# Will this change to a Trainium2 kernel pass its check?

The kernel runs 3 model parts in a row (tinystar, lstm, stablelm) on the 8 cores of one Trainium2 chip. It is written with Tile and Bass and kept as a source tree under src/, which a build step joins into one file. The check builds it, runs it in the instruction-level simulator with the race detector on, and compares the outputs with a reference. The source before the change passes.

## The change

~~~diff
--- a/src/duet.py
+++ b/src/duet.py
@@ -55,22 +55,22 @@
     def pieces(self):
         low, high = (0, 1), (2, 3)
         return (
-            (self.second_drive, self.pump(2), self.drive(1, low), self.turn(3)),
-            (self.drive(1, high), self.own_inputs, self.columns, self.pump(2), self.drive(2, low), self.turn(3)),
-            (self.product(0), self.first_rows, self.pump(2), self.drive(2, high), self.turned_rows(0), self.turn(2)),
-            (self.statistics, self.pump(2), self.drive(3, (0, 1, 2)), self.turn(2)),
-            (self.own_columns, self.pump(2), self.qkv(0), self.drive(3, (3,)), self.turn(2)),
-            (self.pump(2), self.qkv(1), self.product(1), self.rotate, self.turn(2)),
-            (self.queries, self.decode.prepare, self.pump(2), self.scores(0), self.turned_rows(1), self.scores(1), self.rows(0, 1),
+            (self.second_drive, self.pump(3), self.drive(1, low), self.turn(4)),
+            (self.drive(1, high), self.own_inputs, self.columns, self.pump(3), self.drive(2, low), self.turn(2)),
+            (self.product(0), self.first_rows, self.pump(2), self.drive(2, high), self.turned_rows(0), self.turn(4)),
+            (self.statistics, self.pump(3), self.drive(3, (0, 1, 2)), self.turn(2)),
+            (self.own_columns, self.pump(3), self.qkv(0), self.drive(3, (3,))),
+            (self.pump(3), self.qkv(1), self.product(1), self.rotate),
+            (self.queries, self.decode.prepare, self.scores(0), self.pump(3), self.turned_rows(1), self.scores(1), self.rows(0, 1),
              self.weigh(0), self.weigh(1)),
-            (self.pump(2), self.product(2), self.scores(2), self.spread(0), self.spread(1), self.scores(3), self.rows(2, 3), self.mixed(0),
-             self.weigh(2), self.weigh(3), self.mixed(1), self.turned_rows(2)),
+            (self.pump(4), self.scores(2), self.scores(3), self.rows(2, 3), self.spread(0), self.spread(1), self.weigh(2), self.weigh(3),
+             self.qkv(2), self.mixed(0), self.mixed(1), self.spread(2), self.spread(3)),
         )
     def sends(self):
         ls, sl, gather = self.ls, self.sl, self.exchange.gather
         rows = lambda i: lambda: self.outputs.rows(self.exchange, ls, i)
         tokens, store = lambda: self.outputs.tokens(self.exchange, ls), self.outputs
-        return ((), (), (lambda: gather(sl.x[:], ls.first[:]),), (), (rows(0),), (), (rows(1), lambda: store.store_rows(0)), (rows(2), tokens))
+        return ((), (), (lambda: gather(sl.x[:], ls.first[:]),), (), (rows(0),), (), (rows(1), lambda: store.store_rows(0)), (tokens,))
     def run(self, outputs):
         self.outputs = outputs
         lanes, arena, c, ls, sl = self.lanes, self.arena, self.c, self.ls, self.sl
@@ -87,10 +87,11 @@
                 with Section(lanes, "centre") as s:
                     heads.turned(s, arena, c, sl)
         self.mix()
-        outputs.rows(self.exchange, ls, 3)
-        outputs.store_tokens()
         for half in range(2):
             self.exchange.gather(sl.mixall[half][:].rearrange("p r u b -> p r (u b)"), sl.mixt[half][:].rearrange("p u b -> p (u b)"))
+        for i in range(2, 4):
+            outputs.rows(self.exchange, ls, i)
+        outputs.store_tokens()
         for i in range(1, 4):
             outputs.store_rows(i)
         with Section(lanes, "warm") as s:
@@ -105,21 +106,19 @@
     def mix(self):
         d = self.decode
         with Section(self.lanes, "mix") as s:
-            self.stream.pump(s, len(self.stream.loads) - self.stream.sent)
             d.take(s, 0)
             d.take(s, 1)
-            self.product(3)(s)
             d.new_weights(s, 0)
-            d.spread(s, 2)
-            self.qkv(2)(s)
             d.finish(s, 0)
-            d.spread(s, 3)
             d.mix(s, 2)
             d.mix(s, 3)
-            self.turned_rows(3)(s)
+            self.product(2)(s)
             d.new_weights(s, 1)
             d.take(s, 2)
             d.take(s, 3)
             d.finish(s, 1)
+            self.turned_rows(2)(s)
+            self.product(3)(s)
+            self.turned_rows(3)(s)
             s.sp.wait(s.dve, s.dve.n)
 
--- a/src/lstm/cell.py
+++ b/src/lstm/cell.py
@@ -26,7 +26,7 @@
         for k in range(KT):
             last = nc.tensor.matmul(gate(arena, i, t, q), lhsT=p.w_back[:, k, q * P:(q + 1) * P], rhs=state[:, k, :],
                                     start=i + t == 0 and q in (IN, OUT) and k == 0, stop=k == KT - 1, skip_group_check=True)
-            if (q, k) in ((IN, 0), (CELL, KT - 1), (OUT, KT - 1)):
+            if q >= CELL and k == KT - 1:
                 counts.append(s.pe.mark(last))
     s.done(s.pe, p.w_back, arena.pairs[i % 2])
     s.give(p.w_back.name, s.pe)
--- a/src/lstm/steps.py
+++ b/src/lstm/steps.py
@@ -11,20 +11,16 @@
             warm(s, arena, 4, c.ident[:], p.w_back[:, 0, :], 8)
             s.done(s.pe, c.ident)
             cell.drive(s, arena, c, p, 0, (0, 1, 2), (0,))
-            first = most = s.pe.n
+            most = s.pe.n
             cell.drive(s, arena, c, p, 0, (3,), (0,))
             ready = s.pe.n
             s.done(s.pe, state)
         else:
             state = p.state[(n - 1) // 2]
-            first, most, ready = cell.back(s, arena, p, i, t, state[:, (n - 1) % 2])
+            most, ready = cell.back(s, arena, p, i, t, state[:, (n - 1) % 2])
             s.hand(s.pe, state)
         cell.advance(s, arena, p, i, t, most, ready)
-        if n:
-            s.early(s.sp, p.send[1 - t])
-            s.done(s.pe, p.send[1 - t])
-        else:
-            s.sp.wait(s.pe, first)
+        s.sp.wait(s.dve, s.dve.n)
         for piece in pieces:
             piece(s)
     exchange.gather(p.state[i][:, t], p.send[t][:])
--- a/src/schedule.py
+++ b/src/schedule.py
@@ -33,7 +33,7 @@
         for load in loads:
             load.over(slots[slot])
     return [*first, *second[:3], w_back, w_in, h0a, h0b, b_in, w_own, *second[3:], c0, b_row, *keys[:12], *w_q, *w_k, *keys[12:],
-            *values[:10], *w_v, *values[10:], *w_o]
+            *values[:8], *w_v, *values[8:], *w_o]
 def run(tc, ins, outs):
     nc = tc.nc
     arena, lanes = Arena(nc), Lanes(tc, DMAS)
--- a/src/tinystar/layers.py
+++ b/src/tinystar/layers.py
@@ -14,5 +14,5 @@
         if l == 0:
             ffn.run(lanes, arena, c, p, l, stream, exchange, (1, 2, 1))
         else:
-            ffn.run(lanes, arena, c, p, l, stream, exchange, (2, 2, 0), y, tail, lambda s: keys.turn(s, 12))
+            ffn.run(lanes, arena, c, p, l, stream, exchange, (2, 2, 0), y, tail, lambda s: keys.turn(s, 14))
 
~~~

## Review

The diff reorders pieces, sends and mix in src/duet.py, and drops pump-all from mix together with the wait on p.send in src/lstm/steps.py. Which pieces run at which step, and what do drive, turn, pump, product and turned_rows call in src/duet.py before the change?

~~~text
$ cat -n src/duet.py | sed -n '1,80p'
1	from src.common import norm
2	from src.common.order import Section
3	from src.common.types import Act
4	from src.common.warm import warm
5	from src.lstm import cell, project, start, steps
6	from src.stablelm import attend, heads, load, output
7	class Duet:
8	    def __init__(self, lanes, arena, c, ls, sl, keys, stream, exchange, ins, vectors):
9	        self.lanes, self.arena, self.c, self.ls, self.sl, self.stream, self.exchange = lanes, arena, c, ls, sl, stream, exchange
10	        self.keys, self.decode = keys, attend.Decode(lanes.nc, arena, c, sl)
11	        self.own, self.vectors, self.ins = lanes.dma(), vectors, ins
12	    def turn(self, n):
13	        return lambda s: self.keys.turn(s, n)
14	    def pump(self, n):
15	        return lambda s: self.stream.pump(s, n)
16	    def drive(self, i, quarters, step=(0, 1)):
17	        return lambda s: cell.drive(s, self.arena, self.c, self.ls, i, quarters, step)
18	    def second_drive(self, s):
19	        self.drive(0, range(4), (1,))(s)
20	    def columns(self, s):
21	        load.columns(s, self.arena, self.c, self.sl, 4)
22	    def warm(self, n):
23	        def piece(s):
24	            warm(s, self.arena, 5, self.c.ident[:], self.ls.w_back[:, 0, :], n)
25	            s.done(s.pe, self.c.ident)
26	        return piece
27	    def own_inputs(self, s):
28	        project.own_columns(s, self.c, self.ls, s.dve)
29	    def product(self, i):
30	        return lambda s: project.product(s, self.arena, self.c, self.ls, i, 7)
31	    def turned_rows(self, i):
32	        return lambda s: project.turned(s, self.arena, self.c, self.ls, i, 7)
33	    def first_rows(self, s):
34	        project.first_rows(s, self.arena, self.c, self.ls, 6)
35	    def statistics(self, s):
36	        heads.statistics(s, self.sl)
37	    def own_columns(self, s):
38	        load.own_input(s, self.c, self.sl, self.own)
39	    def qkv(self, part):
40	        return lambda s: heads.project(s, self.arena, self.c, self.sl, part)
41	    def rotate(self, s):
42	        heads.rotate(s, self.sl)
43	    def queries(self, s):
44	        heads.spread(s, self.arena, self.c, self.sl, self.decode)
45	    def scores(self, g):
46	        return lambda s: self.decode.scores(s, g)
47	    def rows(self, *groups):
48	        return lambda s: self.decode.rows(s, *groups)
49	    def weigh(self, g):
50	        return lambda s: self.decode.weigh(s, g)
51	    def spread(self, g):
52	        return lambda s: self.decode.spread(s, g)
53	    def mixed(self, g):
54	        return lambda s: self.decode.mix(s, g)
55	    def pieces(self):
56	        low, high = (0, 1), (2, 3)
57	        return (
58	            (self.second_drive, self.pump(2), self.drive(1, low), self.turn(3)),
59	            (self.drive(1, high), self.own_inputs, self.columns, self.pump(2), self.drive(2, low), self.turn(3)),
60	            (self.product(0), self.first_rows, self.pump(2), self.drive(2, high), self.turned_rows(0), self.turn(2)),
61	            (self.statistics, self.pump(2), self.drive(3, (0, 1, 2)), self.turn(2)),
62	            (self.own_columns, self.pump(2), self.qkv(0), self.drive(3, (3,)), self.turn(2)),
63	            (self.pump(2), self.qkv(1), self.product(1), self.rotate, self.turn(2)),
64	            (self.queries, self.decode.prepare, self.pump(2), self.scores(0), self.turned_rows(1), self.scores(1), self.rows(0, 1),
65	             self.weigh(0), self.weigh(1)),
66	            (self.pump(2), self.product(2), self.scores(2), self.spread(0), self.spread(1), self.scores(3), self.rows(2, 3), self.mixed(0),
67	             self.weigh(2), self.weigh(3), self.mixed(1), self.turned_rows(2)),
68	        )
69	    def sends(self):
70	        ls, sl, gather = self.ls, self.sl, self.exchange.gather
71	        rows = lambda i: lambda: self.outputs.rows(self.exchange, ls, i)
72	        tokens, store = lambda: self.outputs.tokens(self.exchange, ls), self.outputs
73	        return ((), (), (lambda: gather(sl.x[:], ls.first[:]),), (), (rows(0),), (), (rows(1), lambda: store.store_rows(0)), (rows(2), tokens))
74	    def run(self, outputs):
75	        self.outputs = outputs
76	        lanes, arena, c, ls, sl = self.lanes, self.arena, self.c, self.ls, self.sl
77	        start.send_inputs(ls, self.exchange)
78	        with Section(lanes, "start_state") as s:
79	            start.start_state(s, arena, c, ls)
80	            c.table(s, Act.Exp)
~~~

Lines 58 to 67 show eight steps; turn and pump stand in lines 12 to 15, qkv is heads.project and scores, spread, weigh are in attend. Steps.py drops first and the early wait, cell.back drops the (IN, 0) mark. What do cell.back, cell.advance and cell.drive in src/lstm/cell.py do with the counts and the state?

~~~text
$ cat -n src/lstm/cell.py | sed -n '1,80p'
1	from src.common.types import P, Act, Alu
2	from src.lstm.config import CELL, FORGET, FT, IN, KT, OUT, SEQS
3	def gate(arena, i, t, q, n=1):
4	    bank = t if q < OUT else 1 - t
5	    return arena.bank(2 * (i % 2) + bank)[:, q * SEQS:(q + n) * SEQS]
6	def fold(s, p):
7	    both = p.w_in[:, 0:2, :]
8	    s.dve.mark(s.lanes.nc.vector.tensor_tensor(both, both, p.w_in[:, FT:KT, :], Alu.add))
9	    s.hand(s.dve, p.w_in)
10	def drive(s, arena, c, p, i, quarters, steps=(0, 1)):
11	    nc = s.lanes.nc
12	    s.claim(s.pe, ("gates", i % 2))
13	    opens = lambda q, t: i > 0 and (q == IN if len(steps) == 2 else t == 0 and q in (IN, OUT))
14	    for q in quarters:
15	        for t in steps:
16	            out = gate(arena, i, t, q)
17	            for k in range(FT):
18	                nc.tensor.matmul(out, lhsT=p.w_in[:, k, q * P:(q + 1) * P], rhs=p.inputs(2 * i + t, k), start=opens(q, t) and k == 0, stop=False,
19	                                 skip_group_check=True)
20	            last = nc.tensor.matmul(out, lhsT=p.b_in[:, q * P:(q + 1) * P], rhs=c.ones[:, 0:SEQS], start=False, stop=False, skip_group_check=True)
21	    s.pe.mark(last)
22	    s.done(s.pe, p.w_in, p.b_in, *(p.xt[min(2 * i + t, 1)] for t in steps), c.ones, arena.pairs[i % 2])
23	def back(s, arena, p, i, t, state):
24	    nc, counts = s.lanes.nc, []
25	    for q in range(4):
26	        for k in range(KT):
27	            last = nc.tensor.matmul(gate(arena, i, t, q), lhsT=p.w_back[:, k, q * P:(q + 1) * P], rhs=state[:, k, :],
28	                                    start=i + t == 0 and q in (IN, OUT) and k == 0, stop=k == KT - 1, skip_group_check=True)
29	            if (q, k) in ((IN, 0), (CELL, KT - 1), (OUT, KT - 1)):
30	                counts.append(s.pe.mark(last))
31	    s.done(s.pe, p.w_back, arena.pairs[i % 2])
32	    s.give(p.w_back.name, s.pe)
33	    return counts
34	def advance(s, arena, p, i, t, most, ready):
35	    nc = s.lanes.nc
36	    old, new = p.cell[t], p.cell[1 - t]
37	    flat = p.gate[:].rearrange("p q b -> p (q b)")
38	    s.act.wait(s.pe, most)
39	    half = s.act.mark(nc.scalar.activation(flat[:, 0:CELL * SEQS], gate(arena, i, t, IN, 2), Act.Tanh, scale=0.5))
40	    tan = s.act.mark(nc.scalar.activation(p.gate[:, CELL, :], gate(arena, i, t, CELL), Act.Tanh))
41	    s.dve.wait(s.act, half)
42	    s.dve.mark(nc.vector.scalar_tensor_tensor(p.prod[:, 1, :], p.gate[:, FORGET, :], 1.0, old[:], Alu.add, Alu.mult))
43	    s.dve.wait(s.act, tan)
44	    s.dve.mark(nc.vector.scalar_tensor_tensor(p.prod[:, 0, :], p.gate[:, IN, :], 1.0, p.gate[:, CELL, :], Alu.add, Alu.mult))
45	    s.dve.wait_self()
46	    n = s.dve.mark(nc.vector.tensor_tensor(p.prod[:, 1, :], p.prod[:, 0, :], p.prod[:, 1, :], Alu.add))
47	    s.act.wait(s.pe, ready)
48	    out = s.act.mark(nc.scalar.activation(p.gate[:, OUT, :], gate(arena, i, t, OUT), Act.Tanh, scale=0.5))
49	    s.give(("gates", i % 2), s.act, out)
50	    s.done(s.act, arena.pairs[i % 2])
51	    s.act.wait(s.dve, n)
52	    n = s.act.mark(nc.scalar.activation(p.prod[:, 0, :], p.prod[:, 1, :], Act.Tanh, scale=0.5))
53	    s.dve.wait_self()
54	    s.dve.mark(nc.vector.tensor_scalar(new[:], p.prod[:, 1, :], 0.5, None, Alu.mult))
55	    s.dve.wait(s.act, out)
56	    s.dve.mark(nc.vector.tensor_scalar(p.gate[:, OUT, :], p.gate[:, OUT, :], 0.5, 0.5, Alu.mult, Alu.add))
57	    s.dve.wait(s.act, n)
58	    s.dve.wait_self()
59	    s.hand(s.act, p.gate, p.prod)
60	    s.dve.mark(nc.vector.tensor_tensor(p.send[t][:], p.gate[:, OUT, :], p.prod[:, 0, :], Alu.mult))
61	    s.hand(s.dve, p.send[t])
62	    s.hand(s.dve, p.gate, p.prod, *p.cell, skip=1)
~~~

Line 60 of src/lstm/cell.py has DVE write p.send[t]; line 29 marks three points, and advance takes most and ready at lines 38 and 47. The diff replaces the guard on p.send[1 - t] by a wait on s.dve.n. Which order do lines of src/lstm/steps.py give the pieces and the gather against those writes?

~~~text
$ cat -n src/lstm/steps.py | sed -n '1,40p'
1	from src.common.order import Section
2	from src.common.warm import warm
3	from src.lstm import cell
4	def run(lanes, arena, c, p, n, exchange, pieces, after):
5	    i, t = divmod(n, 2)
6	    with Section(lanes, f"step{n}") as s:
7	        s.early(s.pe, arena.pairs[i % 2])
8	        if n == 0:
9	            state = p.h0t
10	            cell.back(s, arena, p, 0, 0, state)
11	            warm(s, arena, 4, c.ident[:], p.w_back[:, 0, :], 8)
12	            s.done(s.pe, c.ident)
13	            cell.drive(s, arena, c, p, 0, (0, 1, 2), (0,))
14	            first = most = s.pe.n
15	            cell.drive(s, arena, c, p, 0, (3,), (0,))
16	            ready = s.pe.n
17	            s.done(s.pe, state)
18	        else:
19	            state = p.state[(n - 1) // 2]
20	            first, most, ready = cell.back(s, arena, p, i, t, state[:, (n - 1) % 2])
21	            s.hand(s.pe, state)
22	        cell.advance(s, arena, p, i, t, most, ready)
23	        if n:
24	            s.early(s.sp, p.send[1 - t])
25	            s.done(s.pe, p.send[1 - t])
26	        else:
27	            s.sp.wait(s.pe, first)
28	        for piece in pieces:
29	            piece(s)
30	    exchange.gather(p.state[i][:, t], p.send[t][:])
31	    for piece in after:
32	        piece()
~~~

Line 61 of src/lstm/cell.py hands p.send[t] over after the DVE write, and lines 12 to 15 of src/duet.py call keys.turn and stream.pump. Which lines of src define claim, take, turn and pump, and name mixt and mixall?

~~~text
$ grep -rnE 'def (early|done|hand|give|claim|take|turn|turned|pump|gather|product|prepare|over|wait|mark|rows|store_rows|tokens|store_tokens|bank)\(|\.send\b|mixt|mixall|pairs' src
src/duet.py:12:    def turn(self, n):
src/duet.py:14:    def pump(self, n):
src/duet.py:29:    def product(self, i):
src/duet.py:47:    def rows(self, *groups):
src/duet.py:93:            self.exchange.gather(sl.mixall[half][:].rearrange("p r u b -> p r (u b)"), sl.mixt[half][:].rearrange("p u b -> p (u b)"))
src/outputs.py:11:    def tokens(self, exchange, ls):
src/outputs.py:13:    def rows(self, exchange, ls, i):
src/outputs.py:15:    def store_tokens(self):
src/outputs.py:18:    def store_rows(self, i):
src/tinystar/start.py:27:    s.done(s.act, p.maskt, arena.pairs[3])
src/tinystar/start.py:28:    s.done(s.pe, arena.pairs[3])
src/tinystar/start.py:49:        s.done(s.pe, arena.pairs[2], c.ident)
src/tinystar/start.py:50:        s.done(s.dve, arena.pairs[2])
src/tinystar/start.py:64:        s.done(s.pe, arena.pairs[2], c.ident)
src/tinystar/start.py:65:        s.done(s.dve, arena.pairs[2])
src/tinystar/project.py:29:    s.done(s.dve, arena.pairs[0])
src/tinystar/project.py:30:    s.done(s.pe, p.wkv[l], arena.pairs[0])
src/tinystar/project.py:47:            s.done(lane, arena.pairs[1 + n // 2])
src/tinystar/project.py:49:    s.done(s.pe, p.ht, *arena.pairs[1:])
src/tinystar/ffn.py:29:    s.done(s.dve, arena.pairs[1])
src/tinystar/ffn.py:64:    pairs = arena.pairs
src/tinystar/ffn.py:72:        s.done(s.pe, p.mix, p.rows[l], c.ones, pairs[1], c.ident)
src/tinystar/ffn.py:80:        s.done(s.dve, p.mv, p.rstd, p.xn, p.vec[l], *p.x, pairs[3])
src/tinystar/ffn.py:81:        s.done(s.act, p.vec[l], pairs[3], c.spark, c.minus_half)
src/tinystar/ffn.py:82:        s.done(s.pe, p.xn, c.ident, pairs[3], ups[0])
src/tinystar/ffn.py:93:        s.done(s.pe, p.ht, p.htx[l], *downs, p.hid, p.rows[l], c.ones, *pairs)
src/tinystar/ffn.py:94:        s.done(s.act, p.vec[l], pairs[0], pairs[2], pairs[3])
src/tinystar/ffn.py:95:        s.done(s.dve, pairs[3])
src/tinystar/ffn.py:110:        s.done(s.pe, p.hid, p.partx, p.rows[l], pairs[1], c.ident, c.ones)
src/tinystar/attend.py:16:    def claim(self, *banks):
src/tinystar/attend.py:66:    def turn(self, g, unit):
src/tinystar/attend.py:124:        s, p, (b01, b23, b45, b67) = self.s, self.p, self.arena.pairs
src/schedule.py:48:    buffers = [*(t[:] for t in (*ts.kvall, *ts.htx, ts.partx, *ls.xt, *ls.state, sl.x, *sl.mixall, *sl.y2all)), *outputs.buffers()]
src/common/norm.py:20:def turn(s, c, bank, ps, tiles, ready):
src/common/warm.py:7:        s.done(s.pe, arena.pairs[bank // 2])
src/common/moves.py:2:def turn(s, c, out, tiles, rows=slice(0, P)):
src/common/arena.py:15:    def take(self, name, shape, dtype):
src/common/arena.py:28:        self.pairs = [nc.alloc_psum_tensor(f"banks{2 * i}{2 * i + 1}", [P, 1024], F32) for i in range(4)]
src/common/arena.py:34:    def bank(self, i, n=1):
src/common/arena.py:36:        return self.pairs[i // 2][:, first:first + 512 * n]
(102 lines in all)
~~~

Steps.py line 30 gathers p.send[t] into p.state[i][:, t]; lines 24 and 25 guard p.send[1 - t], the buffer of the step before, and the change drops both. Line 1 imports Section from src/common/order.py. What do early, done, hand, give, claim and the waits of that file do?

~~~text
$ cat -n src/common/order.py | sed -n '1,80p'
1	class Lane:
2	    def __init__(self, engine, sem):
3	        self.engine, self.sem, self.n, self.seen = engine, sem, 0, {}
4	    def mark(self, inst, by=1):
5	        inst.then_inc(self.sem, by)
6	        self.n += by
7	        return self.n
8	    def wait(self, other, n):
9	        if n > self.seen.get(other, 0):
10	            self.engine.wait_ge(other.sem, n)
11	            self.seen[other] = n
12	    def wait_self(self):
13	        self.wait(self, self.n)
14	class Lanes:
15	    def __init__(self, tc, dmas):
16	        nc = tc.nc
17	        self.tc, self.nc = tc, nc
18	        self.spare = [tc.alloc_semaphore(f"dma{i}") for i in range(dmas)]
19	        self.pe = Lane(nc.tensor, tc.alloc_semaphore("lane_pe"))
20	        self.act = Lane(nc.scalar, tc.alloc_semaphore("lane_act"))
21	        self.dve = Lane(nc.vector, tc.alloc_semaphore("lane_dve"))
22	        self.pool = Lane(nc.gpsimd, tc.alloc_semaphore("lane_pool"))
23	        self.sp = Lane(nc.sync, None)
24	        self.dmas = []
25	    def dma(self):
26	        lane = Lane(None, self.spare.pop(0))
27	        self.dmas.append(lane)
28	        return lane
29	class Section:
30	    def __init__(self, lanes, name):
31	        self.lanes, self.name, self.keys, self.credits, self.arrivals = lanes, name, {}, {}, {}
32	        self.ends, self.hands, self.banks = {}, [], {}
33	        self.pe, self.act, self.dve, self.pool, self.sp = lanes.pe, lanes.act, lanes.dve, lanes.pool, lanes.sp
34	    def _all(self):
35	        return [self.pe, self.act, self.dve, self.pool, self.sp, *self.lanes.dmas]
36	    def __enter__(self):
37	        for lane in self._all():
38	            lane.n, lane.seen = 0, {}
39	        self.guard = self.lanes.tc.tile_critical(name=self.name, done=self.keys)
40	        self.guard.__enter__()
41	        return self
42	    def done(self, lane, *tensors):
43	        self.banks.update({(lane, t.name): (lane.n, t) for t in tensors if t.name.startswith("banks")})
44	        self.ends.setdefault(lane, {}).update((t.name, t) for t in tensors if not t.name.startswith("banks"))
45	    def hand(self, lane, *tensors, skip=0):
46	        self.hands.append((lane, lane.n + skip, tensors))
47	    def alone(self, c, lane, *tensors):
48	        self.hand(lane, *tensors)
49	        lane.mark(lane.engine.copy(c.spark[:], c.minus_half[:]) if lane is self.act else lane.engine.engine_nop())
50	    def early(self, lane, *tensors):
51	        lane.engine.clobber_nop([lane.engine.lower_ap(t[:]) for t in tensors])
52	    def give(self, what, lane, n=None):
53	        self.credits.setdefault(what, []).append((lane, lane.n if n is None else n))
54	    def claim(self, lane, *what):
55	        for one in what:
56	            for other, n in self.credits.pop(one, ()):
57	                lane.wait(other, n)
58	    def arrived(self, lane, tensor):
59	        for dma, n in self.arrivals.get(tensor.name, ()):
60	            lane.wait(dma, n)
61	    def load(self, lane, out, in_, *tensors, engine=None, run=None):
62	        cap = {"max_dma_last_dim": run} if run else {}
63	        n = lane.mark((engine or self.lanes.nc.sync).dma_start(out=out, in_=in_, **cap), 16)
64	        if tensors:
65	            self.done(lane, *tensors)
66	        return n
67	    def __exit__(self, *args):
68	        if args[0] is None:
69	            for (lane, _), (n, bank) in self.banks.items():
70	                self.keys.setdefault((lane.sem, n), []).append(bank[:])
71	            for lane, n, tensors in self.hands:
72	                self.keys.setdefault((lane.sem, min(n, lane.n)), []).extend(t[:] for t in tensors)
73	            for lane in self._all():
74	                if lane.n:
75	                    self.keys.setdefault((lane.sem, lane.n), []).extend(t[:] for t in self.ends.get(lane, {}).values())
76	        return self.guard.__exit__(*args)
~~~

In src/common/order.py, early is a clobber on the lane, done and hand record the count that releases a tensor, and claim waits for given counts; the lines do not show whether the lost p.send guard mattered. Duet.product and turned_rows, moved in mix, call src/lstm/project.py: which memory and credits do they write and claim?

~~~text
$ cat -n src/lstm/project.py | sed -n '1,60p'
1	import concourse.bass as bass
2	from src.common import moves
3	from src.common.types import P, Alu
4	from src.lstm.config import AHEAD, FT, KT, PER, SEQS
5	def own_columns(s, c, p, lane):
6	    for i, n in enumerate(AHEAD):
7	        src = p.xt[i][:].rearrange("p r (n f b) -> p n f r b", f=FT, b=PER)[:, :, bass.ds(c.pid % FT, 1)]
8	        out = p.xown[:, i:i + n, :].rearrange("p n (f r b) -> p n f r b", f=1, r=8)
9	        lane.mark((s.lanes.nc.scalar.copy if lane is s.act else s.lanes.nc.vector.tensor_copy)(out, src))
10	    s.done(lane, p.xown, *p.xt)
11	def product(s, arena, c, p, i, bank):
12	    nc = s.lanes.nc
13	    ps = arena.bank(bank)[:, 0:2 * SEQS]
14	    s.claim(s.pe, bank)
15	    for k in range(KT):
16	        last = nc.tensor.matmul(ps, lhsT=p.w_own[:, k, :], rhs=p.state[i][:, :, k, :], start=k == 0, stop=k == KT - 1)
17	    s.dve.wait(s.pe, s.pe.mark(last))
18	    by_core = lambda t: t.rearrange("p (r b) -> p r b", r=8)
19	    for t in range(2):
20	        out, x = p.yt[:, t, :].rearrange("p (b r) -> p r b", r=8), by_core(p.xown[:, 2 * i + t, :])
21	        last = nc.vector.scalar_tensor_tensor(out, by_core(ps[:, t * SEQS:(t + 1) * SEQS]), p.b_own[:, 0:1], x, Alu.add, Alu.add)
22	    n = s.dve.mark(last)
23	    s.give(bank, s.dve)
24	    s.give("yt", s.dve, n)
25	    s.done(s.pe, p.w_own, p.state[i], arena.pairs[bank // 2])
26	    s.done(s.dve, p.yt, p.b_own, p.xown, arena.pairs[bank // 2])
27	def turned(s, arena, c, p, i, bank):
28	    ps = arena.bank16(bank)[0:SEQS, 0:2 * P]
29	    s.claim(s.pe, bank, "yt")
30	    n = moves.turn(s, c, ps, [p.yt[:, t, :] for t in range(2)])
31	    s.give(bank, s.act, moves.copy_after(s, s.act, p.y1[i][:].rearrange("p t u -> p (t u)"), ps, (s.pe, n)))
32	    s.done(s.pe, p.yt, c.ident, arena.pairs[bank // 2])
33	    s.hand(s.act, p.y1[i])
34	    s.done(s.act, arena.pairs[bank // 2])
35	def first_rows(s, arena, c, p, bank):
36	    ps = arena.bank16(bank)[:, 0:P]
37	    s.claim(s.pe, bank, "yt")
38	    n = moves.turn(s, c, ps, [p.yt[:].rearrange("p t b -> p (t b)")[:, 0:P]])
39	    s.give(bank, s.dve, moves.copy_after(s, s.dve, p.first[:], ps, (s.pe, n)))
40	    s.done(s.pe, p.yt)
41	    s.hand(s.dve, p.first)
~~~

Lines 17 and 29 to 31 of src/lstm/project.py order the reads and writes of p.yt and bank 7, with claim and give per section. Between product(2) and turned_rows(2) the changed mix runs take, new_weights and finish. Line 6 of src/duet.py names attend: which banks and tiles do its spread, mix, take, new_weights and finish use?

~~~text
$ cat -n src/stablelm/attend.py | sed -n '62,141p'
62	        s.done(s.dve, p.stat, pair)
63	        s.done(s.act, p.stat, p.weights, pair)
64	    def spread(self, s, g):
65	        nc, p = self.nc, self.p
66	        col = lambda i: p.stat[:, i, g:g + 1]
67	        self.follow(s, s.dve, "weighed", g)
68	        s.dve.mark(nc.vector.tensor_tensor(col(4), col(3), col(2), Alu.add))
69	        s.dve.wait_self()
70	        s.dve.mark(nc.vector.reciprocal(col(4), col(4)))
71	        s.dve.wait_self()
72	        s.dve.mark(nc.vector.tensor_scalar(p.weights[:, g, :], p.weights[:, g, :], col(4), None, Alu.mult))
73	        s.dve.mark(nc.vector.tensor_tensor(col(5), col(2), col(4), Alu.mult))
74	        s.dve.wait_self()
75	        s.dve.mark(nc.vector.transpose(p.back[:, g, :], p.weights[:, g, :]))
76	        s.dve.wait_self()
77	        src = p.back[:, g, :].rearrange("p (r s b) -> p r s b", r=2, s=2)
78	        out = p.px[g][:].rearrange("p r (h s) b -> p h r s b", s=2)
79	        s.act.wait(s.dve, s.dve.n)
80	        self.follow(s, s.act, "cleared")
81	        for h in range(HEADS):
82	            rows = slice(h * PER, (h + 1) * PER)
83	            moves.copy(s, s.dve if h < 2 else s.act, out[rows, h], src[rows])
84	        for lane in (s.act, s.dve):
85	            self.note(s, lane, "spread", g)
86	            s.done(lane, p.stat, p.weights, p.back, p.px[g])
87	    def mix(self, s, g):
88	        nc, p, bank = self.nc, self.p, MIX[g]
89	        s.claim(s.pe, bank)
90	        self.follow(s, s.pe, "spread", g)
91	        ps = self.arena.bank(bank)[:, 0:8 * PER]
92	        for b in range(g * PER, (g + 1) * PER):
93	            values, at = p.values[b // CHUNK], b % PER * 8
94	            s.arrived(s.pe, values)
95	            for pair in range(2):
96	                last = nc.tensor.matmul(ps[:, at:at + 8], lhsT=values[:, b % CHUNK, pair * P:(pair + 1) * P], rhs=p.px[g][:, pair, :, b % PER],
97	                                        start=at == 0 and pair == 0, stop=b % PER == PER - 1 and pair == 1, skip_group_check=True)
98	        s.pe.mark(last)
99	        self.note(s, s.pe, "mixed", g)
100	        s.done(s.pe, p.px[g], self.arena.pairs[bank // 2], *p.values[PARTS * g:PARTS * (g + 1)])
101	    def take(self, s, g):
102	        p, pair = self.p, self.arena.pairs[MIX[g] // 2]
103	        src = self.arena.bank(MIX[g])[:, 0:8 * PER].rearrange("p (b h s) -> p s h b", h=HEADS, s=2)
104	        for t, lane in enumerate((s.act, s.dve)):
105	            rows = slice(t * E, (t + 1) * E)
106	            self.follow(s, lane, "mixed", g)
107	            moves.copy(s, lane, p.m1[rows, :, g * PER:(g + 1) * PER], src[rows, t])
108	            self.note(s, lane, "taken", g)
109	            s.give(MIX[g], lane)
110	            s.done(lane, p.m1, pair)
111	    def new_weights(self, s, half):
112	        rows = slice(half * 64, half * 64 + 64)
113	        for g in (2 * half, 2 * half + 1):
114	            self.follow(s, s.dve, "spread", g)
115	        s.dve.wait_self()
116	        s.claim(s.pe, 6)
117	        s.give(6, s.dve, regroup(s, self.p, self.arena.bank(6), self.p.stat[:, 5, :], self.p.stat[:, 6, :], half, rows))
118	    def finish(self, s, half):
119	        nc, p = self.nc, self.p
120	        rows = slice(half * 64, half * 64 + 64)
121	        for g in (2 * half, 2 * half + 1):
122	            self.follow(s, s.pe, "taken", g)
123	        s.claim(s.pe, 2 + half)
124	        ps = self.arena.bank(2 + half)[rows, 0:OWN]
125	        for h in range(HEADS):
126	            last = nc.tensor.matmul(ps[:, h * E:(h + 1) * E], lhsT=p.m1[:, h, rows], rhs=p.stack[:], start=h == 0, stop=h == 3, skip_group_check=True)
127	        n = s.pe.mark(last)
128	        heads = lambda t: t.rearrange("p (h e) -> p h e", e=E)
129	        new = heads(p.qkv[rows, 2 * OWN:])
130	        s.claim(s.dve, "qkv")
131	        s.dve.wait_self()
132	        s.dve.mark(nc.vector.tensor_tensor(heads(p.mix32[rows, :]), new, p.stat[rows, 6, :].unsqueeze(2).to_broadcast([64, HEADS, E]), Alu.mult))
133	        s.dve.wait_self()
134	        s.dve.wait(s.pe, n)
135	        n = s.dve.mark(nc.vector.tensor_tensor(p.mixb[rows, :], p.mix32[rows, :], ps, Alu.add))
136	        s.claim(s.pe, 7)
137	        s.pe.wait(s.dve, n)
138	        out = self.arena.bank16(7)[:, 0:P]
139	        n = moves.turn(s, self.c, out, [p.mixb[rows, u * P:(u + 1) * P] for u in range(2)], rows)
140	        s.give(7, s.dve, moves.copy_after(s, s.dve, p.mixt[half][:].rearrange("p u b -> p (u b)"), out, (s.pe, n)))
141	        s.done(s.pe, p.m1, p.stack, p.mixb, self.c.ident, self.arena.pairs[1], self.arena.pairs[3])
~~~

attend.py lines 64 to 141 show finish claiming bank 7 and copying into p.mixt, mix reading p.values and p.px, spread writing p.px. The possible hazards are bank or byte sharing of px, mixt and yt, values or weights not loaded by pump, and credits lost in mix. Where does src/stablelm/plan.py place the px, mixt and qkv of these lines?

~~~text
$ cat -n src/stablelm/plan.py | sed -n '1,75p'
1	from src.common.types import BF16, F32, P
2	from src.stablelm.config import BATCH, CHUNK, GROUPS, HALF, HEADS, KT, OWN, PER, ROT, RUN
3	KB = 1024
4	VALUES = (("ring", 45 * KB), ("ring", 18 * KB), ("ring", 27 * KB), ("ring", 36 * KB), ("raw", 0), ("ring", 0), ("keys", 0), ("keys", 8 * KB))
5	class Plan:
6	    def __init__(self, arena):
7	        const = arena.region("const", skip=14 * KB + 512)
8	        self.rows = const.take("sl_rows", [2 * KT, P], BF16)
9	        self.vec = const.take("sl_vec", [P, 2 * KT], F32)
10	        self.bias = const.take("sl_bias", [P, 3 * OWN], BF16)
11	        self.cs16 = const.take("sl_cs16", [P, 4, ROT], BF16)
12	        self.cs = const.take("sl_cs", [P, 4, ROT], F32)
13	        self.stack = const.take("sl_stack", [P, OWN // HEADS], BF16)
14	        self.place = const.take("sl_place", [P, PER], F32)
15	        self.quarter = const.take("sl_quarter", [P, GROUPS], F32)
16	        self.w = [arena.region("ring", skip=skip * KB).take(f"sl_w{n}", [P, KT, OWN], BF16) for n, skip in (("q", 0), ("k", 9), ("v", 54))]
17	        self.w_o = arena.region("ring", skip=9 * KB).take("sl_w_o", [P, KT, OWN], BF16)
18	        keys = arena.region("keys")
19	        self.keys = [keys.take(f"sl_k{i}", [P, CHUNK, P, 2], BF16) for i in range(BATCH // CHUNK)]
20	        keys = arena.region("keys", skip=P)
21	        self.raw = [keys.take(f"sl_raw{i}", [P, CHUNK, RUN], BF16) for i in range(BATCH // CHUNK)]
22	        places = [(name, skip + at) for name, skip in VALUES for at in (0, 4 * KB)]
23	        self.values = [arena.region(name, skip=skip).take(f"sl_v{i}", [P, CHUNK, RUN], BF16) for i, (name, skip) in enumerate(places)]
24	        early = arena.region("act")
25	        self.x = early.take("sl_x", [P, 8, P], BF16)
26	        self.xown = early.take("sl_xown", [P, OWN], BF16)
27	        self.st = early.take("sl_st", [P, 2, 6], F32)
28	        self.mv = early.take("sl_mv", [P, 2], F32)
29	        self.rstd = early.take("sl_rstd", [P, 1], F32)
30	        self.stat = early.take("sl_stat", [P, 8, GROUPS], F32)
31	        self.ht = arena.region("act", skip=26112).take("sl_ht", [P, KT, P], BF16)
32	        early = arena.region("act", skip=26112 + 4 * KB)
33	        self.qkv = early.take("sl_qkv", [P, 3 * OWN], F32)
34	        self.rot = early.take("sl_rot", [P, 2, 8 * 2 * ROT], F32)
35	        self.qd = early.take("sl_qd", [P, OWN], BF16)
36	        self.qx = early.take("sl_qx", [P, 2, HEADS, BATCH], BF16)
37	        assert early.at <= arena.region("act", skip=36 * KB).at
38	        late = arena.region("act", skip=8 * KB)
39	        self.y2all = [late.take(f"sl_y2all{i}", [P, 8, OWN], BF16) for i in range(2)]
40	        self.xn = arena.region("act", skip=43904).take("sl_xn", [P, HALF], BF16)
41	        dead = arena.region("const", skip=2 * KB)
42	        self.scores = dead.take("sl_scores", [P, GROUPS, P], F32)
43	        self.back = dead.take("sl_back", [P, GROUPS, P], BF16)
44	        self.weights = dead.take("sl_weights", [P, GROUPS, P], BF16)
45	        self.px = [dead.take(f"sl_px{g}", [P, 2, 8, PER], BF16) for g in range(GROUPS)]
46	        self.conv = dead.take("sl_conv", [P, 2, P], F32)
47	        assert dead.at <= arena.region("const", skip=11 * KB).at
48	        late = arena.region("act", skip=16 * KB)
49	        self.m1 = late.take("sl_m1", [P, HEADS, P], BF16)
50	        self.mix32 = late.take("sl_mix32", [P, OWN], F32)
51	        self.mixb = late.take("sl_mixb", [P, OWN], BF16)
52	        self.mixt = [late.take(f"sl_mixt{i}", [P, 2, P // 2], BF16) for i in range(2)]
53	        self.y2 = [late.take(f"sl_y2{i}", [P, OWN], BF16) for i in range(2)]
54	        late = arena.region("act", skip=3 * KB)
55	        self.mixall = [late.take(f"sl_mixall{i}", [P, 8, 2, P // 2], BF16) for i in range(2)]
~~~

Plan.py lines 48 to 53 place sl_m1, sl_mix32, sl_mixb, sl_mixt from offset 16 KB of region act, where other plans may also lie. The changed mix runs finish(0), which writes mix32, mixb and mixt, before product(2) and product(3), which read xown and state. Where does src/lstm/plan.py place xown, yt, state, first, y1 and send?

~~~text
$ cat -n src/lstm/plan.py | sed -n '1,60p'
1	from src.common.types import BF16, F32, P
2	from src.lstm.config import AHEAD, FT, HID, KT, PER, SEQS, STEPS
3	class Plan:
4	    def inputs(self, n, k):
5	        src = self.xt[0] if n == 0 else self.xt[1]
6	        return src[:].rearrange("p r (n f b) -> p n f r b", f=FT, b=PER)[:, max(n - 1, 0), k]
7	    def __init__(self, arena):
8	        early = arena.region("act", skip=3072)
9	        self.xt = [early.take(f"ls_xt{i}", [P, 8, n * FT * PER], BF16) for i, n in enumerate(AHEAD)]
10	        act = arena.region("act", skip=12 * 1024)
11	        self.state = [act.take(f"ls_state{i}", [P, 2, KT, SEQS], BF16) for i in range(4)]
12	        h0t = act.at
13	        self.h0t = act.take("ls_h0t", [P, KT, SEQS], BF16)
14	        self.xown = arena.place("ls_xown", [P, STEPS, SEQS], BF16, h0t)
15	        act = arena.region("act", skip=36 * 1024)
16	        self.send = [act.take(f"ls_send{i}", [P, SEQS], BF16) for i in range(2)]
17	        self.cell = [act.take(f"ls_cell{i}", [P, SEQS], F32) for i in range(2)]
18	        self.gate = act.take("ls_gate", [P, 4, SEQS], F32)
19	        self.prod = act.take("ls_prod", [P, 2, SEQS], F32)
20	        self.xsend = act.take("ls_xsend", [P, STEPS, FT, PER], BF16)
21	        self.yt = act.take("ls_yt", [P, 2, SEQS], BF16)
22	        self.y1 = [act.take(f"ls_y1{i}", [SEQS, 2, P], BF16) for i in range(4)]
23	        self.y0 = arena.region("act", skip=46080).take("y0", [P, FT * P], BF16)
24	        const = arena.region("const", skip=11 * 1024)
25	        self.w_own = const.take("ls_w_own", [P, KT, P], BF16)
26	        self.b_in = const.take("ls_b_in", [P, 4 * P], BF16)
27	        self.b_own = const.take("ls_b_own", [P, 1], F32)
28	        raw = arena.region("raw")
29	        self.w_in = raw.take("ls_w_in", [P, KT, 4 * P], BF16)
30	        self.w_back = raw.take("ls_w_back", [P, KT, 4 * P], BF16)
31	        keys = arena.region("keys", skip=60 * 1024 + P)
32	        self.h0 = [keys.take(f"ls_h0{i}", [SEQS, HID // 2], BF16) for i in range(2)]
33	        late = arena.region("ring", skip=62 * 1024)
34	        self.c0 = late.take("ls_c0", [SEQS, P], BF16)
35	        self.b_row = late.take("ls_b_row", [1, P], BF16)
36	        self.first = late.take("ls_first", [P, P], BF16)
~~~

lstm/plan.py lines 10 to 14 place ls_state0 to 3 consecutively from 12 KB of act, then xown; sl_m1 begins at 16 KB. Whether product(2) would read bytes that take(0) and finish(0) overwrote depends on sizes. Which values do KT, SEQS, HEADS and OWN have, and where is pump defined and called?

~~~text
$ grep -rnE '^[A-Z0-9_, ]*\b(SEQS|KT|HID|HEADS|OWN|MIX|PER|GROUPS)\b[A-Z0-9_, ]* = |pump\(|def (region|place|take)\(|class Stream|claims? =|"(act|ring|const|raw|keys)":|FEATURES? =' src
src/duet.py:14:    def pump(self, n):
src/duet.py:15:        return lambda s: self.stream.pump(s, n)
src/duet.py:58:            (self.second_drive, self.pump(2), self.drive(1, low), self.turn(3)),
src/duet.py:59:            (self.drive(1, high), self.own_inputs, self.columns, self.pump(2), self.drive(2, low), self.turn(3)),
src/duet.py:60:            (self.product(0), self.first_rows, self.pump(2), self.drive(2, high), self.turned_rows(0), self.turn(2)),
src/duet.py:61:            (self.statistics, self.pump(2), self.drive(3, (0, 1, 2)), self.turn(2)),
src/duet.py:62:            (self.own_columns, self.pump(2), self.qkv(0), self.drive(3, (3,)), self.turn(2)),
src/duet.py:63:            (self.pump(2), self.qkv(1), self.product(1), self.rotate, self.turn(2)),
src/duet.py:64:            (self.queries, self.decode.prepare, self.pump(2), self.scores(0), self.turned_rows(1), self.scores(1), self.rows(0, 1),
src/duet.py:66:            (self.pump(2), self.product(2), self.scores(2), self.spread(0), self.spread(1), self.scores(3), self.rows(2, 3), self.mixed(0),
src/duet.py:108:            self.stream.pump(s, len(self.stream.loads) - self.stream.sent)
src/tinystar/config.py:2:TOKENS, D, HEADS, E, FFN = 1024, 768, 12, 64, 3072
src/tinystar/config.py:3:KT = D // 128
src/tinystar/config.py:11:GROUPS, PER = 3, 4
src/tinystar/start.py:37:        stream.pump(s, 2)
src/tinystar/project.py:66:        stream.pump(s, loads)
src/tinystar/ffn.py:71:        stream.pump(s, loads[0])
src/tinystar/ffn.py:96:        stream.pump(s, loads[1])
src/tinystar/ffn.py:109:        stream.pump(s, loads[2])
src/tinystar/attend.py:133:        stream.pump(s, loads)
src/common/arena.py:5:    "const": (0, 17 * KB),
src/common/arena.py:6:    "act": (17 * KB, 47616),
src/common/arena.py:7:    "ring": (17 * KB + 47616, 63 * KB),
src/common/arena.py:8:    "raw": (80 * KB + 47616, 16 * KB),
src/common/arena.py:9:    "keys": (96 * KB + 47616, 64 * KB + 128),
src/common/arena.py:15:    def take(self, name, shape, dtype):
src/common/arena.py:29:    def place(self, name, shape, dtype, at):
src/common/arena.py:31:    def region(self, name, skip=0):
src/common/stream.py:26:    def take(self):
src/common/stream.py:29:class Stream:
src/common/stream.py:36:    def pump(self, s, n=1):
src/common/types.py:6:GROUPS = [list(range(CORES))]
src/lstm/config.py:1:STEPS, SEQS, HID = 8, 96, 1024
src/lstm/config.py:2:KT = HID // 128
src/lstm/config.py:4:FIRST_I, PER = 32, 12
src/build.py:181:    def place(name):
src/stablelm/config.py:1:BATCH, D, HEADS, E, PAST = 128, 2048, 4, 64, 128
src/stablelm/config.py:3:KT = D // 128
src/stablelm/config.py:4:OWN = HEADS * E
src/stablelm/config.py:6:GROUPS, PER = 4, 32
(41 lines in all)
~~~

SEQS is 96 and KT 8, so each ls_state takes 2*8*96*2 = 3072 bytes: state2 lies at 18432 to 21504 of act, and sl_mixb starts at 16384+1024+1024 = 18432. Finish(0) therefore overwrites state2 before product(2). What do docs say of a read of bytes that another tensor has overwritten?

~~~text
$ grep -rnE 'another tensor|other tensor|stale|uninitiali[sz]ed|unwritten|never written|overwritten' docs
(library or docs, not printed)
~~~

The grep over src placed pump at src/common/stream.py line 36, and the diff removes the pump of the remaining loads from mix. How does pump issue and order a load, and may the SP queue block on a reader in the same section?

~~~text
$ cat -n src/common/stream.py | sed -n '1,60p'
1	RING = 10
2	RUN, LONG = 512, 1536
3	def split(out, in_, n):
4	    return [(out[:, i:i + n], in_[:, i:i + n]) for i in range(0, out.shape[1], n)]
5	class Load:
6	    def __init__(self, tensor, *copies, run=None):
7	        self.tensor, self.copies, self.names, self.run = tensor, copies, [tensor.name], run
8	    def over(self, *tensors):
9	        self.names += [t.name for t in tensors]
10	        return self
11	class Slots:
12	    def __init__(self, tensors):
13	        self.tensors, self.put, self.got = tensors, 0, 0
14	    def free(self, s, *tensors):
15	        s.hand(s.pe, *tensors)
16	        for t in tensors:
17	            s.give(t.name, s.pe)
18	    def load(self, view, run=RUN):
19	        self.put += 1
20	        t = self.tensors[(self.put - 1) % len(self.tensors)]
21	        return Load(t, *split(t[:], view, 1 if run == RUN else 2), run=run)
22	    def halves(self, low, high, run=RUN):
23	        load, n = self.load(low), 1 if run == RUN else 2
24	        half = load.tensor.shape[0] // 2
25	        return Load(load.tensor, *split(load.tensor[0:half], low, n), *split(load.tensor[half:], high, n), run=run)
26	    def take(self):
27	        self.got += 1
28	        return self.tensors[(self.got - 1) % len(self.tensors)]
29	class Stream:
30	    def __init__(self, lanes):
31	        self.lanes = lanes
32	        self.rings = [lanes.dma() for i in range(RING)]
33	        self.loads, self.sent = [], 0
34	    def add(self, loads):
35	        self.loads += loads
36	    def pump(self, s, n=1):
37	        for load in self.loads[self.sent:self.sent + n]:
38	            lane = self.rings[self.sent % RING]
39	            s.sp.wait(lane, lane.n)
40	            s.claim(s.sp, *load.names)
41	            for out, in_ in load.copies:
42	                s.load(lane, out, in_, run=load.run)
43	            s.hand(lane, load.tensor)
44	            s.arrivals.setdefault(load.tensor.name, []).append((lane, lane.n))
45	            self.sent += 1
~~~

The docs grep did not show how the simulator reports such a read. Stream.py lines 36 to 45 make SP wait on the ring and on the credits of the same section. Does the check report the state2 overlap as a bad read?

## Verdict

1. The change moves product(2) from step 7 into mix, after finish(0). It also retimes pump and turn, and replaces the send guard by an SP wait on DVE.
2. Placement: lstm/plan.py lines 10-11 start the states at act 12288. With SEQS 96 and KT 8 each takes 2*8*96*2 = 3072 bytes, so state2 covers 12288+2*3072 = 18432 to 21504. In stablelm/plan.py lines 48-52, m1 (4*128*2 = 1024 bytes) and mix32 (256*4 = 1024 bytes) follow 16384, so mixb starts at 18432 and mixt0 at 18432+512 = 18944, both inside state2.
3. Before, product(2) read state2 in step 7, ahead of mix. Now attend.py line 135 writes mixb rows 0 to 63 and line 140 writes mixt0 first; project.py line 16 then reads state2 as lhs partner.
4. Bank 7 credits (attend.py line 140, project.py line 14) order that read after the writes, so this pair is no race: the overwritten bytes are read every time.
5. The yt reuse is closed: project.py line 29 claims yt, and product(3) stands behind turned_rows(2) on PE. State3 (21504 to 24576) lies above mixt1, which ends at 19456.
6. The SP wait follows advance, whose lines await PE, ACT and DVE only. Open: the load total against the lost final pump, keys.turn(14), and w_v order; likely sound. The overlap weighs most; a bad read is likelier than a plain mismatch.

Forecast: bad read.

## The check

~~~text
tile_stack_tinystar_lstm_stablelm.py: 35 modules, 1683 lines
E   concourse.bass_interp.WorkerFailure: Worker process crashed during simulation: 1 (exit code 1), 2 (exit code 1), 3 (exit code 1), 4 (exit code 1), 5 (exit code 1), 6 (exit code 1), 7 (exit code 1), 8 (exit code 1)
E   Worker 1 raised RuntimeError: Attempt to read data for sbuf tensor timed_kernel/ls_state2_147 (id: 60) accessed memory that's potentially conflicting with
E     - timed_kernel/sl_mixb_258 (debug: Some(OpDebugInfo(OpDebugInfoData { op_name: None, tensorizer_id: None, filename: Some("tile_stack_tinystar_lstm_stablelm.py"), lineno: Some(40), bass_funcname: Some("common_arena__Arena.place"), kernel_name: Some("test_tile_stack_tinystar_lstm_stablelm:timed_kernel"), 
E    [len(self.mem_ids) = 185]
E   caused by RuntimeError: in instruction I-4909: OpDebugInfo(OpDebugInfoData { op_name: None, tensorizer_id: None, filename: Some("tile_stack_tinystar_lstm_stablelm.py"), lineno: Some(385), bass_funcname: Some("lstm_project__product"), kernel_name: Some("test_tile_stack_tinystar_lstm_stablelm:timed_kernel"), 
E   (The other workers' errors are in this exception's `raised`, and on stderr.)
1 failed
~~~

## Finding the cause

The message names the read of ls_state2 in product against sl_mixb, the overlap of lstm/plan.py and stablelm/plan.py. One candidate is product(2) before finish(0) in mix; its bank 7 and yt accesses then move among take, new_weights and mix. What does the changed mix and the code after it in src/duet.py look like?

~~~text
$ cat -n src/duet.py | sed -n '74,130p'
74	    def run(self, outputs):
75	        self.outputs = outputs
76	        lanes, arena, c, ls, sl = self.lanes, self.arena, self.c, self.ls, self.sl
77	        start.send_inputs(ls, self.exchange)
78	        with Section(lanes, "start_state") as s:
79	            start.start_state(s, arena, c, ls)
80	            c.table(s, Act.Exp)
81	            load.small(s, self.ins, sl, self.vectors)
82	            self.keys.turn(s, 6)
83	        for n, (pieces, sends) in enumerate(zip(self.pieces(), self.sends())):
84	            steps.run(lanes, arena, c, ls, n, self.exchange, pieces, sends)
85	            if n == 3:
86	                norm.power(lanes, c, sl, self.exchange.cc.last_trigger)
87	                with Section(lanes, "centre") as s:
88	                    heads.turned(s, arena, c, sl)
89	        self.mix()
90	        for half in range(2):
91	            self.exchange.gather(sl.mixall[half][:].rearrange("p r u b -> p r (u b)"), sl.mixt[half][:].rearrange("p u b -> p (u b)"))
92	        for i in range(2, 4):
93	            outputs.rows(self.exchange, ls, i)
94	        outputs.store_tokens()
95	        for i in range(1, 4):
96	            outputs.store_rows(i)
97	        with Section(lanes, "warm") as s:
98	            warm(s, arena, 0, self.c.ident[:], sl.w[2][:, 0:2, :], 5)
99	            s.done(s.pe, sl.w[2], self.c.ident)
100	        for half in range(2):
101	            output.run(lanes, arena, sl, half)
102	            rows = slice(half * 64, half * 64 + 64)
103	            self.exchange.to_first(sl.y2all[half][rows], sl.y2[half][rows], lambda r: sl.y2all[half][rows, r, :])
104	        for half in range(2):
105	            outputs.store_last(sl.y2all[half], half)
106	    def mix(self):
107	        d = self.decode
108	        with Section(self.lanes, "mix") as s:
109	            d.take(s, 0)
110	            d.take(s, 1)
111	            d.new_weights(s, 0)
112	            d.finish(s, 0)
113	            d.mix(s, 2)
114	            d.mix(s, 3)
115	            self.product(2)(s)
116	            d.new_weights(s, 1)
117	            d.take(s, 2)
118	            d.take(s, 3)
119	            d.finish(s, 1)
120	            self.turned_rows(2)(s)
121	            self.product(3)(s)
122	            self.turned_rows(3)(s)
123	            s.sp.wait(s.dve, s.dve.n)
~~~

Attend.py lines 87 to 140 use MIX, follow, note and regroup, none shown yet: which banks does MIX name, and which banks do scores and rows use?

~~~text
$ cat -n src/stablelm/attend.py | sed -n '1,63p'
1	from src.common import moves
2	from src.common.types import P, Act, Alu, Axis
3	from src.stablelm.config import CHUNK, E, HEADS, OWN, PARTS, PER, SCALE
4	from src.stablelm.heads import regroup
5	SCORES = MIX = (4, 5, 0, 1)
6	class Decode:
7	    def __init__(self, nc, arena, c, p):
8	        self.nc, self.arena, self.c, self.p = nc, arena, c, p
9	        self.counts = {}
10	    def note(self, s, lane, *key):
11	        self.counts.setdefault((s, *key), []).append((lane, lane.n))
12	    def follow(self, s, lane, *key):
13	        for other, n in self.counts.get((s, *key), ()):
14	            lane.wait(other, n)
15	    def prepare(self, s):
16	        for px in self.p.px:
17	            s.dve.mark(self.nc.vector.memset(px[:], 0.0))
18	        self.note(s, s.dve, "cleared")
19	        s.done(s.dve, *self.p.px)
20	    def scores(self, s, g):
21	        nc, p, bank = self.nc, self.p, SCORES[g]
22	        s.claim(s.pe, bank)
23	        ps = self.arena.bank(bank)[:, 0:P].rearrange("p (h b) -> p h b", b=PER)
24	        for keys in p.keys[PARTS * g:PARTS * (g + 1)]:
25	            s.claim(s.pe, ("turned", keys.name))
26	        self.follow(s, s.pe, "queries")
27	        for b in range(g * PER, (g + 1) * PER):
28	            keys = p.keys[b // CHUNK]
29	            for t in range(2):
30	                last = nc.tensor.matmul(ps[:, :, b % PER], lhsT=keys[:, b % CHUNK, :, t], rhs=p.qx[:, t, :, b], start=b % PER + t == 0,
31	                                        stop=b % PER + t == PER, skip_group_check=True)
32	        s.pe.mark(last)
33	        self.note(s, s.pe, "scored", g)
34	        for keys in p.keys[PARTS * g:PARTS * (g + 1)]:
35	            s.give(keys.name, s.pe)
36	        s.done(s.pe, p.qx, self.arena.pairs[bank // 2], *p.keys[PARTS * g:PARTS * (g + 1)])
37	    def turned_scores(self, g):
38	        return self.arena.bank(SCORES[g])[:, P:2 * P]
39	    def rows(self, s, *groups):
40	        p, counts = self.p, []
41	        for g in groups:
42	            self.follow(s, s.act, "scored", g)
43	            counts.append(moves.copy(s, s.act, p.scores[:, g, :], self.arena.bank(SCORES[g])[:, 0:P]))
44	            s.done(s.act, p.scores, self.arena.pairs[SCORES[g] // 2])
45	        for g, n in zip(groups, counts):
46	            s.pe.wait(s.act, n)
47	            s.pe.mark(self.nc.tensor.transpose(self.turned_scores(g), p.scores[:, g, :], self.c.ident32[:]))
48	            self.note(s, s.pe, "rows", g)
49	            s.done(s.pe, p.scores, self.arena.pairs[SCORES[g] // 2], self.c.ident32)
50	    def weigh(self, s, g):
51	        nc, p, pair = self.nc, self.p, self.arena.pairs[SCORES[g] // 2]
52	        col = lambda i: p.stat[:, i, g:g + 1]
53	        self.follow(s, s.dve, "rows", g)
54	        s.dve.mark(nc.vector.reduce_max(col(1), self.turned_scores(g), axis=Axis.X))
55	        s.dve.wait_self()
56	        n = s.dve.mark(nc.vector.tensor_scalar(col(1), col(1), col(0), -SCALE, Alu.max, Alu.mult))
57	        s.act.wait(s.dve, n)
58	        s.act.mark(nc.scalar.activation(p.weights[:, g, :], self.turned_scores(g), Act.Exp, bias=col(1), scale=SCALE, accum_out=col(3)))
59	        s.act.mark(nc.scalar.activation(col(2), col(0), Act.Exp, bias=col(1), scale=SCALE))
60	        s.give(SCORES[g], s.act)
61	        self.note(s, s.act, "weighed", g)
62	        s.done(s.dve, p.stat, pair)
63	        s.done(s.act, p.stat, p.weights, pair)
~~~

Duet.qkv calls heads.project and now runs part 2 in step 7, where mixed(0) and mixed(1) follow. Which banks, claims and gives do the lines of src/stablelm/heads.py hold?

~~~text
$ grep -rnE 'bank|claim|give|done|hand|def |pairs|arrived' src/stablelm/heads.py
4:def halves(p):
7:def statistics(s, p):
9:    s.hand(s.dve, p.x)
10:def turned(s, arena, c, p):
12:    s.done(s.dve, p.mv, p.rstd, p.xn, p.x)
14:        n = norm.turn(s, c, 6 + h, arena.bank16(6 + h), [p.xn[:, k * P:(k + 1) * P] for k in range(4 * h, 4 * h + 4)], ready[h])
17:    s.done(s.pe, p.xn, c.ident, arena.pairs[3])
18:def scaled(s, lane, arena, p, h):
19:    ps = arena.bank16(6 + h)
23:    s.give(6 + h, lane)
24:    s.give(("ht", h), lane)
25:    s.done(lane, p.ht, p.vec, arena.pairs[3])
26:def project(s, arena, c, p, n):
28:    bank, cols = 6 + n % 2, slice(n * OWN, (n + 1) * OWN)
29:    s.claim(s.pe, bank)
30:    ps = arena.bank(bank)[:, 0:OWN]
32:        s.claim(s.pe, ("ht", h))
36:    s.give(p.w[n].name, s.pe, k)
38:    s.give(bank, lane, moves.copy_after(s, lane, p.qkv[:, cols], ps, (s.pe, k)))
39:    s.give("qkv", lane)
40:    s.hand(s.pe, p.ht)
41:    s.done(s.pe, p.w[n], p.bias, c.ones, arena.pairs[3])
42:    s.done(lane, p.qkv, arena.pairs[3])
43:def rotate(s, p):
47:    s.claim(s.dve, "qkv")
61:    s.done(s.dve, p.qkv, p.rot, p.cs, p.stat)
62:    s.done(s.act, p.qkv, p.qd)
63:def regroup(s, p, ps, values, out, picks, rows=slice(0, P)):
73:    s.done(s.pe, p.conv, p.quarter)
74:    s.done(s.dve, p.conv, p.place, p.stat)
76:def spread(s, arena, c, p, decode):
78:    ps = arena.bank16(6)[:, 0:2 * P]
79:    s.claim(s.pe, 6)
84:        s.give(6, lane, moves.copy_after(s, lane, p.qx[rows, :, h, :], src, (s.pe, n), (s.dve, cleared)))
86:        s.done(lane, p.qx, arena.pairs[3])
87:    s.claim(s.pe, 7)
88:    s.give(7, s.dve, regroup(s, p, arena.bank(7), p.stat[:, 7, :], p.stat[:, 0, :], 0))
89:    s.done(s.pe, p.qd, c.ident, arena.pairs[3])
~~~

Attend.py line 5 sets MIX to banks 4, 5, 0, 1, new_weights uses bank 6, and product and finish use bank 7 under claims, so product(2) can stand after the takes. Src/duet.py lines 109 to 122 confirm finish(0) before product(2), and heads.py line 28 puts qkv(2) in bank 6 of step 7. Does product(2) before new_weights(0) pass?

The message names a read of ls_state2 in product that meets bytes last written as sl_mixb. In region act, ls_state2 covers 12288+2*3072 = 18432 to 21504 (lstm/plan.py lines 10-11), and sl_mixb starts at 16384+1024+1024 = 18432 (stablelm/plan.py lines 48-51), with sl_mixt0 behind it at 18432+512 = 18944. In mix, finish(0) on line 112 of duet.py writes mixb and mixt0 (attend.py lines 135 and 140). Product(2) on line 115 then reads state2 (project.py line 16). Bank 7 credits order the read after the writes, so the bytes are already replaced. The change set it off by moving product(2) from step 7, where it preceded mix, to a place behind finish(0). Product(3) reads ls_state3 from 21504 on, above mixt1.

~~~diff
--- a/src/duet.py
+++ b/src/duet.py
@@ -108,11 +108,11 @@
         with Section(self.lanes, "mix") as s:
             d.take(s, 0)
             d.take(s, 1)
+            self.product(2)(s)
             d.new_weights(s, 0)
             d.finish(s, 0)
             d.mix(s, 2)
             d.mix(s, 3)
-            self.product(2)(s)
             d.new_weights(s, 1)
             d.take(s, 2)
             d.take(s, 3)
~~~

The check likely passes: product(2) reads state2 before finish(0) writes mixb, DVE waits for that product before its own mixb write, finish(0) claims bank 7 after product(2), and turned_rows(2) still claims yt ahead of product(3). A later defect of the change elsewhere remains possible.

~~~text
tile_stack_tinystar_lstm_stablelm.py: 35 modules, 1683 lines
Relative error of output 0 in the simulator: 4.565e-03
Relative error of output 1 in the simulator: 4.891e-03
Relative error of output 2 in the simulator: 5.973e-03
1 passed
~~~

The fix was run again with one part left out at a time (lines of the changed kernel):
- src/duet.py:111: needed; without it: E   AssertionError: relative error 5.685956e-01 > 2e-2 in output 1
- src/duet.py:115: needed; without it: E   concourse.bass_interp.WorkerFailure: Worker process crashed during simulation: 1 (exit code 1), 2 (exit code 1), 3 (exit code 1), 4 (exit code 1), 5 (exit code 1), 6 (exit code 1), 7 (exit code 1)

## Why

In region act, ls_state2 covers offsets 18432 to 21504 (src/lstm/plan.py); sl_mixb and sl_mixt0 begin inside it at 18432 and 18944 (src/stablelm/plan.py). The change moved product(2) from step 7 to a place behind finish(0) in the mix of src/duet.py. Finish(0) writes both tiles; product(2), ordered after it through bank 7, then reads state2. The failed run names ls_state2, sl_mixb and product. With product(2) moved ahead of new_weights(0) and finish(0) the check passed; with the late product(2) kept as well it crashed again, its printed line naming no tensor. The runs do not isolate the part of sl_mixt0.

In these runs, product(2) standing only ahead of finish(0) held, and a product(2) behind finish(0), whose sl_mixb shares bytes with state2, failed.

Read before the verdict: src/duet.py:1-80, src/lstm/cell.py:1-80, src/lstm/steps.py:1-40, src/common/order.py:1-80, src/lstm/project.py:1-60, src/stablelm/attend.py:62-141, src/stablelm/plan.py:1-75, src/lstm/plan.py:1-60, src/common/stream.py:1-60.
